# Will this change to a Trainium2 kernel pass its check?

The kernel runs 3 model parts in a row (pythia410, gru, glmedge) on the 8 cores of one Trainium2 chip. It is written with Tile and Bass and kept as a source tree under src/, which a build step joins into one file. The check builds it, runs it in the instruction-level simulator with the race detector on, and compares the outputs with a reference. The source before the change passes.

## The change

~~~diff
--- a/src/common/consts.py
+++ b/src/common/consts.py
@@ -1,6 +1,6 @@
 from src.common.names import ALU, BF16, F32, FAR, P
 def table():
-    return [("ident", (P, P), BF16), ("ones", (P, P), BF16), ("avg", (P, P), BF16), ("mask", (P, 2, P), BF16), ("power", (P, 1), F32)]
+    return [("ident", (P, P), BF16), ("ones", (P, P), BF16), ("avg", (P, P), BF16), ("mask", (P, 2, P), BF16), ("power", (P, 1), F32), ("ident32", (P, P), F32)]
 def make(L, k):
     pool = L.pool
     g = pool.eng
--- a/src/common/norms.py
+++ b/src/common/norms.py
@@ -1,6 +1,20 @@
-from src.common.names import ALU
-def rsqrt(dve, pool, out, v, eps, power):
-    read = dve.mark(dve.eng.tensor_scalar(out, v, eps, None, op0=ALU.add))
-    pool.wait(read)
-    return read, pool.mark(pool.eng.tensor_tensor(out, out, power.to_broadcast(list(out.shape)), op=ALU.pow))
+from src.common.names import ALU, P
+from src.common.pe import chain
+def power(L, k, col, v, eps):
+    dve, pool, n = L.dve, L.pool, v.shape[0]
+    a = dve.mark(dve.eng.tensor_scalar(col, v, eps, None, op0=ALU.add))
+    pool.wait(k.ready, a)
+    return pool.mark(pool.eng.tensor_tensor(col, col, k.power[0:n, :], op=ALU.pow))
+def inverse_root(L, k, ring, tiles, n, eps, col):
+    pe, blocks = L.pe, [(at, min(P, n - at)) for at in range(0, n, P)]
+    bank, done = ring.take(pe), []
+    for j, (at, rows) in enumerate(blocks):
+        v = bank.f32(2)[0:rows, j:j + 1]
+        L.dve.wait(pe.mark(chain(pe, v, [(t[:, at:at + rows], k.avg[:, 0:1]) for t in tiles])))
+        done.append(power(L, k, col[0:rows, j:j + 1], v, eps))
+    yield 0.3
+    pe.wait(*done, k.wide_in)
+    for j, (at, rows) in enumerate(blocks):
+        ins = pe.eng.matmul(bank.f32(n)[:, at:at + rows], col[0:rows, j:j + 1].to_broadcast([rows, P]), k.ident32[0:rows, 0:rows], start=True, stop=True)
+    return bank, pe.mark(ins)
 
--- a/src/glmedge/attend.py
+++ b/src/glmedge/attend.py
@@ -21,9 +21,9 @@
     yield 0.7
     m.s = bank = ring.take(pe)
     s = bank.t[0:BG, 0:257]
-    pe.wait(a, pr)
+    pe.wait(a, pr, k.wide_in)
     for j in range(2):
-        pe.eng.transpose(s[:, j * P:(j + 1) * P], m.sT[:, j, :], m.ident32[:])
+        pe.eng.transpose(s[:, j * P:(j + 1) * P], m.sT[:, j, :], k.ident32[:])
     m.s_in = pe.mark(pe.eng.matmul(s[:, 256:257], m.pr[:].rearrange("p b g -> p (b g)"), m.one[:], start=True, stop=True))
     yield 0.7
 def soft(L, m, k, ring):
--- a/src/glmedge/plan.py
+++ b/src/glmedge/plan.py
@@ -4,9 +4,9 @@
 BG = B * G
 def early():
     return [("wkv", (P, KT, 256), BF16), ("kT", (P, B, 2, P), BF16), ("vc", (P, B, 2, P), BF16), ("kc", (P, 2, 4, 2, P), BF16, (0, 3)), ("csb", (P, 2), BF16),
-            ("csf", (P, 2), F32), ("swap", (P, 64, 2), BF16), ("rt", (P, P), BF16), ("sel", (BG, B), BF16), ("one", (P, 1), F32), ("ident32", (P, P), F32),
+            ("csf", (P, 2), F32), ("swap", (P, 64, 2), BF16), ("rt", (P, P), BF16), ("sel", (BG, B), BF16), ("one", (P, 1), F32),
             ("yg", (P, CORES, 48), BF16), ("y", (P, CORES, B), BF16), ("sqy", (P, CORES, B), BF16), ("h", (P, KT, B), BF16),
-            ("rs", (P, B), F32), ("qkv", (P, 6, B), BF16), ("qT", (P, B, G), BF16), ("kn", (P, B), BF16), ("vn", (B, P), BF16),
+            ("rs", (P, 2), F32), ("root", (P, B), F32), ("qkv", (P, 6, B), BF16), ("qT", (P, B, G), BF16), ("kn", (P, B), BF16), ("vn", (B, P), BF16),
             ("pr", (P, B, G), F32), ("mx", (BG, 2), F32), ("den", (BG, 2), F32),
             ("pn", (BG, B), BF16), ("pT", (P, 2, BG), BF16), ("pnT", (B, BG), BF16),
             ("mixb", (P, G, B), BF16), ("y2T", (P, 2, 48), BF16)]
--- a/src/glmedge/prepare.py
+++ b/src/glmedge/prepare.py
@@ -17,7 +17,6 @@
     dve = L.dve
     e = dve.eng
     dve.wait(*m.cs_in, m.swap_in, k.ready)
-    e.tensor_copy(m.ident32[:], k.ident[:])
     a = dve.mark(e.tensor_copy(m.csf[:], m.csb[:]))
     dve.wait(a)
     a = dve.mark(e.tensor_scalar(m.rt[:], m.swap[:].rearrange("p i r -> p (i r)"), m.csf[:, 1:2], None, op0=ALU.mult))
--- a/src/glmedge/project.py
+++ b/src/glmedge/project.py
@@ -1,5 +1,5 @@
 from src.common.names import ALU, BF16, CORES, P, bass
-from src.common.norms import rsqrt
+from src.common.norms import inverse_root
 from src.common.pe import chain
 from src.glmedge.config import B, EPS, G, KT
 def rms(L, m, v, k, ring, pid, yg_in):
@@ -12,13 +12,12 @@
     for i in range(2):
         ins = dve.eng.tensor_tensor(m.h[:, 8 * i:8 * i + 8, :], m.y[:], v.f32("e_g_a", 8 * i, 8).unsqueeze(2).to_broadcast([P, 8, B]), op=ALU.mult)
     m.h_in = dve.mark(ins)
-    bank = ring.take(pe)
     pe.wait(a)
-    a = pe.mark(chain(pe, bank.f32(B), [(k.avg[:], m.sqy[:, i, :]) for i in range(CORES)]))
-    dve.wait(a)
-    read, m.rs_in = rsqrt(dve, L.pool, m.rs[:], bank.f32(B), EPS, k.power[:])
-    bank.free = (read,)
-    yield 0.3
+    root, r = yield from inverse_root(L, k, ring, [m.sqy[:, i, :] for i in range(CORES)], B, EPS, m.rs)
+    act.wait(r)
+    m.root_in = act.mark(act.eng.copy(m.root[:], root.f32(B)))
+    root.free = (m.root_in,)
+    yield 0.1
 def project(L, m, ring):
     pe, dve = L.pe, L.dve
     bank = ring.take(pe)
@@ -28,8 +27,8 @@
         pe.wait(m.h_in, *(m.wkv_in if c > 3 else m.wq_in))
         a = pe.mark(chain(pe, out[:, c, :], [(w[:, i, :], m.h[:, i, :]) for i in range(KT)]))
         yield 0.45
-    dve.wait(a, m.rs_in)
-    m.qkv_in = dve.mark(dve.eng.tensor_tensor(m.qkv[:], out, m.rs[:].unsqueeze(1).to_broadcast([P, 6, B]), op=ALU.mult))
+    dve.wait(a, m.root_in)
+    m.qkv_in = dve.mark(dve.eng.tensor_tensor(m.qkv[:], out, m.root[:].unsqueeze(1).to_broadcast([P, 6, B]), op=ALU.mult))
     bank.free = (m.qkv_in,)
     yield 0.0
 def rotate(L, m, k, ring):
--- a/src/gru/mlp.py
+++ b/src/gru/mlp.py
@@ -1,5 +1,5 @@
 from src.common.names import ACT, ALU, P
-from src.common.norms import rsqrt
+from src.common.norms import inverse_root
 from src.common.pe import chain, turn
 from src.gru.config import B, EPS, KT
 def project(L, m, v, ring, X, odd, s0, s1):
@@ -7,7 +7,7 @@
     bank = ring.take(pe)
     pe.wait(m.h_in[s1], *m.wo_in)
     done = pe.mark(chain(pe, bank.f32(s1 - s0, B), [(m.wo[:, i, :], m.hT[:, s0 + 1:s1 + 1, i, :]) for i in range(KT)]))
-    x, x1 = odd.rearrange("p c t -> p (c t)")[:, cols], m.rs[:, 0, 0:n]
+    x, x1 = odd.rearrange("p c t -> p (c t)")[:, cols], m.x1[:, 0:n]
     dve.wait(done, v.ready)
     a = dve.mark(dve.eng.scalar_tensor_tensor(m.x1h[:, cols], bank.f32(n), v.f32("g_b_o"), x, op0=ALU.add, op1=ALU.add))
     b = dve.mark(dve.eng.scalar_tensor_tensor(x1, bank.f32(n), v.f32("g_b_o"), x, op0=ALU.add, op1=ALU.add))
@@ -39,21 +39,20 @@
         ins = chain(pe, out[:, u, :], [(m.wup[:, i, u * P:(u + 1) * P], m.cc[:, i, 0:n]) for i in range(KT)])
     done = pe.mark(ins)
     yield 16 * (0.004 + n * 0.00047)
-    other = ring.take(pe)
     pe.wait(m.sq_in)
-    a = pe.mark(chain(pe, other.f32(n), [(k.avg[:], m.sq[:, i, 0:n]) for i in range(KT)]))
-    dve.wait(a)
-    read, r = rsqrt(dve, L.pool, m.rs[:, 1, 0:n], other.f32(n), EPS, k.power[:])
-    other.free = (read,)
+    root, r = yield from inverse_root(L, k, ring, [m.sq[:, i, :] for i in range(KT)], n, EPS, m.rs)
+    act.wait(r, m.x1_in[s0])
+    r = act.mark(act.eng.copy(m.x1[:, 0:n], root.f32(n)))
+    root.free = (r,)
     dve.wait(r, done)
-    a = dve.mark(dve.eng.tensor_tensor(out, out, m.rs[:, 1, 0:n].unsqueeze(1).to_broadcast([P, 2, n]), op=ALU.mult))
+    a = dve.mark(dve.eng.tensor_tensor(out, out, m.x1[:, 0:n].unsqueeze(1).to_broadcast([P, 2, n]), op=ALU.mult))
     act.wait(a, m.hid_sent)
     for u in range(2):
         ins = act.eng.activation(m.hid[:, u * n:u * n + n], out[:, u, :], ACT.Relu, bias=m.bup[:, u:u + 1])
     a = act.mark(ins)
     bank.free = (a,)
     m.hg_in, m.hid_sent = X.hid.gather(m.hg[:, :, 0:2 * n], m.hid[:, 0:2 * n], "R p x -> S p R x", a)
-    yield 8 * (0.004 + n * 0.00047)
+    yield n * 0.0022
 def narrow(L, m, k, ring, X, Q, y1d, s0, s1):
     pe, act, n = L.pe, L.act, (s1 - s0) * B
     blocks = [(at, min(P, n - at)) for at in range(0, n, P)]
--- a/src/gru/plan.py
+++ b/src/gru/plan.py
@@ -7,7 +7,7 @@
             ("wdn", (P, 2 * KT, P), BF16), ("bcol", (P, 3, B), BF16), ("h0", (B, 9, P), BF16), ("hT", (P, STEPS + 1, KT, B), BF16),
             ("th", (P, 2 * B), F32), ("mine", (P, 2, B), BF16), *gates, ("bup", (P, 2), F32),
             ("x1h", (P, STEPS * B), BF16), ("x1l", (P, STEPS * B), BF16), ("xa", (P, KT, MOST), BF16), ("cc", (P, KT, MOST), BF16),
-            ("sq", (P, KT, MOST), BF16), ("rs", (P, 2, MOST), F32), ("hid", (P, 2 * MOST), BF16), ("hg", (P, CORES, 2 * MOST), BF16),
+            ("sq", (P, KT, MOST), BF16), ("x1", (P, MOST), F32), ("rs", (P, 2), F32), ("hid", (P, 2 * MOST), BF16), ("hg", (P, CORES, 2 * MOST), BF16),
             ("brow", (1, P), BF16), ("yT", (P, 48), BF16), ("rows", (P, 2, P), BF16)]
 def place(arena, at):
     t, end = arena.table("g", table(), at)
--- a/src/pythia410/ln.py
+++ b/src/pythia410/ln.py
@@ -1,4 +1,5 @@
 from src.common.names import ALU, BF16, P
+from src.common.norms import power
 from src.common.pe import turn
 from src.pythia410.config import EPS, KT, D
 def norm(L, m, k, ring, X, j):
@@ -11,12 +12,7 @@
     dve.wait(a)
     a = dve.mark(e.bn_aggr(m.mv[0:n, j, :], m.st[0:n, j].rearrange("p a s -> p (a s)")))
     dve.wait(a)
-    a = dve.mark(e.tensor_scalar(m.rs[0:n, j:j + 1], m.mv[0:n, j, 1:2], EPS, None, op0=ALU.add))
-    dve.wait(a)
-    a = dve.mark(e.reciprocal(m.rs[0:n, j:j + 1], m.rs[0:n, j:j + 1]))
-    act.wait(a)
-    a = act.mark(act.eng.sqrt(m.rs[0:n, j:j + 1], m.rs[0:n, j:j + 1]))
-    dve.wait(a)
+    dve.wait(power(L, k, m.rs[0:n, j:j + 1], m.mv[0:n, j, 1:2], EPS))
     a = dve.mark(e.tensor_scalar(m.xh[0:n, j, :], x, m.mv[0:n, j, 0:1], m.rs[0:n, j:j + 1], op0=ALU.subtract, op1=ALU.mult))
     yield 0.0
     bank = ring.take(pe)
@@ -30,9 +26,7 @@
         m.xs_in[c] = act.mark(act.eng.copy(m.xs[:, c], tx[:, :, 32 * i:32 * i + 32]))
     bank.free = (m.xs_in[c],)
     yield 0.3
-def warm(L, m, k, ring):
-    L.act.wait(k.ready)
-    L.act.eng.sqrt(m.mx[:, 0, 0, 0:1], k.ones[:, 0:1])
+def warm(L, k, ring):
     bank = ring.take(L.pe)
     L.pe.wait(k.ready)
     for _ in range(12):
--- a/src/pythia410/plan.py
+++ b/src/pythia410/plan.py
@@ -2,13 +2,13 @@
 from src.common.names import BF16, CORES, F32, P
 from src.pythia410.config import CH, CHUNKS, D, KT, NT, T
 def front():
-    return [("land", (P, 3, CORES, KT, 32), BF16, (0, 3)), ("xT1", (P, KT, CH), BF16, (0, 3)), ("xT0", (P, KT, CH), BF16), ("wqkv", (P, 3, KT, P), BF16), ("wup", (P, KT, 512), BF16), ("xb", (P, 2, 2, CH), BF16), ("sq", (P, 2, 2, CH), BF16), ("tn", (P, 2, 2, CH), BF16)]
+    return [("land", (P, 3, CORES, KT, 32), BF16, (0, 3)), ("xT1", (P, KT, CH), BF16, (0, 3)), ("xT0", (P, KT, CH), BF16), ("wqkv", (P, 3, KT, P), BF16), ("wup", (P, KT, 512), BF16)]
 def back():
     return [("bqkv", (P, 6, 64), F32), ("brow", (1, 3, P), BF16), ("bup", (P, 4), F32), ("bout", (P, 1), F32),
             ("vecb", (P, 38), BF16), ("vec", (P, 38), F32), ("cs", (P, 2, 8, NT), BF16), ("st", (P, 2, 2, 6), F32), ("mv", (P, 2, 2), F32), ("rs", (P, 2), F32), 
             ("fr", (P, 2, 4, 16), F32), ("m4", (P, 2, 4, 4, 8), F32), ("qb", (P, 2, 4, 64), BF16),
             ("wdn", (P, 4, D), BF16), ("wo", (P, D), BF16), ("qk", (66, 4, T), BF16), ("va", (P, NT, 2, 65), BF16),
-            ("mx", (P, 2, 2, 4), F32), ("nm", (P, 2, 2), BF16), ("xs", (P, CHUNKS, KT, 32), BF16, (0, 4)), ("pT", (P, 4, NT, P), BF16, (1, 5)), ("rc", (P, 2, 2), F32),
+            ("mx", (P, 2, 2, 4), F32), ("idle", (P, 1), F32), ("nm", (P, 2, 2), BF16), ("xs", (P, CHUNKS, KT, 32), BF16, (0, 4)), ("pT", (P, 4, NT, P), BF16, (1, 5)), ("rc", (P, 2, 2), F32),
             ("mix", (P, 2, 2, 64), BF16), ("mixT", (P, 2, CH), BF16), ("hid", (P, 2, 4, CH), BF16),
             ("part", (P, CORES, CH), BF16, (1, 5)), ("recv", (P, CORES, CH), BF16),
             ("xc", (P, NT, P), BF16), ("y0T", (P, CH), BF16), ("odd", (P, 4, P), BF16), ("rowsT", (P, 2, P), BF16),
@@ -23,7 +23,7 @@
     m.xT = [m.xT0, m.xT1]
     m.xh_done, m.x_in, m.xs_in, m.land_in, m.xT_in, m.xT_done, m.vec_in = {}, {}, {}, {}, {}, {}, {}
     m.qb_free, m.qk_in, m.v_in, m.nm_in, m.nm_free, m.pT_in, m.pT_free = [None] * 2, {}, {}, {}, [None] * 2, {}, [None] * 4
-    m.mix_free, m.mixT_in, m.mixT_free, m.xb_free, m.hid_in, m.hid_free = [None] * 2, {}, [None] * 2, [None] * 2, {}, [None] * 2
+    m.mix_free, m.mixT_in, m.mixT_free, m.hid_in, m.hid_free = [None] * 2, {}, [None] * 2, {}, [None] * 2
     m.part_in, m.part_sent, m.mix_in, m.recv_in, m.y_read, m.rows_sent, m.xg_in = {}, None, {}, {}, None, (), {}
     return m, mid, end
 
--- a/src/pythia410/prepare.py
+++ b/src/pythia410/prepare.py
@@ -5,6 +5,7 @@
 def constants(L, m, k):
     m.ones_in = L.pool.mark(L.pool.eng.memset(m.va[:, :, :, 64:65], 1.0))
     L.act.wait(k.ready)
+    k.wide_in = L.act.mark(L.act.eng.copy(k.ident32[:], k.ident[:]))
     for h in range(2):
         ins = L.act.eng.copy(m.qk[64:66, 2 + h, :], k.ident[64:66, 64 + h:65 + h].to_broadcast([2, T]))
     m.pick_in = L.act.mark(ins)
@@ -46,7 +47,5 @@
     b = dve.mark(dve.eng.tensor_tensor(m.bup[:], out, m.vec[:, 32:36], op=ALU.add))
     dve.eng.tensor_tensor(m.bout[:], m.vec[:, 36:37], m.vec[:, 37:38], op=ALU.add)
     bank.free = (b,)
-    dve.wait(b)
-    dve.eng.tensor_scalar(m.bup[:], m.bup[:], 0.5, None, op0=ALU.mult)
     m.wup_ready = fold(dve, [m.wup[:, j, :] for j in range(KT)], m.vec[:, 16:16 + KT], a, ready)
 
--- a/src/pythia410/up.py
+++ b/src/pythia410/up.py
@@ -1,35 +1,16 @@
-from math import pi, sqrt
-from src.common.names import ACT, ALU
+from src.common.names import ACT
 from src.common.pe import chain
 from src.pythia410.config import CH, KT
-A = sqrt(2 / pi)
-def up(L, m, ring, c):
-    pe, act, dve = L.pe, L.act, L.dve
-    for hh in range(2):
+def up(L, m, k, ring, c):
+    pe, act = L.pe, L.act
+    for h in range(4):
         bank = ring.take(pe)
-        s = bank.f32(2, CH)
         pe.wait(m.xT_in[c], m.wup_ready)
-        for a in range(2):
-            h = 2 * hh + a
-            ins = chain(pe, s[:, a, :], [(m.wup[:, i, h:512:4], m.xT[c % 2][:, i, :]) for i in range(KT)])
-            if a == 0:
-                yield 1.0
-        done = pe.mark(ins)
-        m.xT_done[c] = done
-        y, q, t = m.xb[:, hh], m.sq[:, hh], m.tn[:, hh]
-        act.wait(done, m.xb_free[hh])
-        for f, o in ((ACT.Identity, y), (ACT.Square, q)):
-            for a in range(2):
-                ins = act.eng.activation(o[:, a, :], s[:, a, :], f, bias=m.bup[:, 2 * hh + a:2 * hh + a + 1], scale=0.5)
-        e = act.mark(ins)
-        bank.free = (e,)
-        dve.wait(e)
-        x = dve.mark(dve.eng.tensor_scalar(q, q, 8 * 0.044715 * A, 2 * A, op0=ALU.mult, op1=ALU.add))
-        dve.wait(x)
-        x = dve.mark(dve.eng.tensor_tensor(q, q, y, op=ALU.mult))
-        act.wait(x)
-        x = act.mark(act.eng.activation(t, q, ACT.Tanh))
-        dve.wait(x, m.hid_free[c % 2])
-        m.xb_free[hh] = m.hid_in[c] = dve.mark(dve.eng.scalar_tensor_tensor(m.hid[:, c % 2, 2 * hh:2 * hh + 2, :], t, 1.0, y, op0=ALU.add, op1=ALU.mult))
+        m.xT_done[c] = pe.mark(chain(pe, bank.f32(CH), [(m.wup[:, i, h:512:4], m.xT[c % 2][:, i, :]) for i in range(KT)]))
+        act.wait(m.xT_done[c], m.hid_free[c % 2])
+        m.hid_in[c] = act.mark(act.eng.activation(m.hid[:, c % 2, h, :], bank.f32(CH), ACT.Gelu_apprx_tanh, bias=m.bup[:, h:h + 1]))
+        bank.free = (m.hid_in[c],)
+        if h == 3:
+            act.eng.activation(m.idle[:], k.ones[:, 0:1], ACT.Exp)
         yield 1.0
 
--- a/src/schedule.py
+++ b/src/schedule.py
@@ -22,10 +22,10 @@
     loads.vectors(p, S, w.pi, 0)
     loads.biases(p, S, w.pi)
     loads.qkv_weights(p, Q, w.pi)
+    loads.angles(p, S, w.pi)
+    loads.vectors(p, S, w.pi, 1)
     loads.up_weights(p, S, w.pi)
-    loads.vectors(p, S, w.pi, 1)
-    loads.angles(p, S, w.pi)
-    warm(L, p, k, ring)
+    warm(L, k, ring)
     run(norm(L, p, k, ring, w.X, 0))
     send(p, w.X, 0)
 def prepares(w):
@@ -51,14 +51,16 @@
     yield from e_prepare.rotation(L, e, k)
 def fronts(w):
     L, p, k, ring = w.L, w.p, w.k, w.ring
-    yield from spread(L, p, 0)
     for c in range(5):
         yield from qkv(L, p, k, ring, c)
-        yield from up(L, p, ring, c)
-        if c < 4:
-            yield from spread(L, p, c + 1)
         for t in (2 * c, 2 * c + 1):
             yield from attend.peaks(L, p, k, ring, t)
+def spreads(w):
+    for c in range(5):
+        yield from spread(w.L, w.p, c)
+def ups(w):
+    for c in range(5):
+        yield from up(w.L, w.p, w.k, w.ring, c)
 def backs(w):
     L, p, k, ring = w.L, w.p, w.k, w.ring
     for c in range(5):
@@ -115,24 +117,27 @@
     e_loads.values(e, S, w.ei)
     yield 0.0
     for q in range(6):
+        if q == 4:
+            e_loads.q_weights(e, S, w.ei, p.xT_in[4], p.xT_done[3])
+            yield 0.0
         e_loads.keys(e, S, w.ei, q)
         if q:
             yield 0.0
-    e_loads.q_weights(e, S, w.ei, p.xT_in[4], p.xT_done[3])
-    yield 0.0
     e_loads.out_weights(e, S, w.ei, p.xT_done[4])
     yield 0.0
 ORDER = (
-    ("PNPPOFPTTFFLNLFF FFFF F FFFF",
-     "FLO BB F BBBB FF BBBB FFBFF F BBBBBBBBB",
-     "FFFF O F BB F L BBBB FF CT BBBB L FFBCFF BBBBBBBBB",
-     "GGGGG F FFFFFFFF FC BB FT GGR KL M BBBBBBBB FF KL BBBB R O FFBCRFFR GGGGG BBBBBBBBB R",
-     "F FFFFFFFF R GGR BB C BBBB KL BBBB KL BBBB GGGR GG BCR BBBBBBBBB R L"),
-    ("FF GG C FF C FFRRFFL GGGGG FFFFFF R FFFFFF R BB EKR GG EEK BBBBBB EEEEE BBBBBB R",),
-    ("R BBBB E B EE BBBB R E BBBBB R E R EE C EEE C R",),
+    ("PNPPOXPTTFFLNLXUUFFUU FFFF",
+     "FLO BB F BBBB UU FF BBBBB UUX BBBBBBBBB",
+     "FFFF O F BB F L BBBB UU FF CT BBBBB UUC L BBBBBBBBB",
+     "GGGGG X FFFFFFFF FC BB FT GGR KL M BBBBBBBB FF KL UU BBBB R O BCUU RR GGGGGR BBBBBBBBB R",
+     "X FFFFFFFF L R GGR BB C BBBB KL BBBB KL BBBB GGGR GG BCR BBBBBBBBB R",
+     "FF R GG C FF UUUU"),
+    ("CL RR GGGGG FFFFFF R FFFFFF R BB EKR EGG RK EEEE BBBBBB EEE BBBBBB RR",
+     "BBBB E B EE BBBB"),
+    ("R E BBBBB RR E R EE C EEE C R",),
 )
 def parts(w):
-    chains = dict(P=prepares(w), N=norm(w.L, w.p, w.k, w.ring, w.X, 1), F=fronts(w), B=backs(w), C=close(w), T=late_sends(w), O=others(w), G=gru_steps(w), R=gru_rows(w),
+    chains = dict(P=prepares(w), N=norm(w.L, w.p, w.k, w.ring, w.X, 1), F=fronts(w), U=ups(w), X=spreads(w), B=backs(w), C=close(w), T=late_sends(w), O=others(w), G=gru_steps(w), R=gru_rows(w),
                   M=g_prepare.mlp(w.L, w.g, w.v, w.ring), K=glm_keys(w), E=glm(w), L=later_loads(w))
     rows = [*w.y0d[0:3], w.y1d[0]], [w.y0d[3], *w.y1d[1:3]], [w.y0d[4], w.y1d[3], w.y2d]
     begin(w)
~~~

## Review

The diff replaces rsqrt by inverse_root, which writes col from columns made on PE, one per block of at most P rows, and shrinks m.rs in src/gru/plan.py to (P, 2). This look asks where rs, MOST, rsqrt, ident32, wide_in and Ring stand in src, so that sizes and users of the changed tiles can be listed.

~~~text
$ grep -rnE '\brs\b|MOST|rsqrt|ident32|wide_in|x1_in|Ring|class .*ank|xb_free|rs_in' src
src/main.py:6:from src.common.banks import Ring, all_banks
src/main.py:42:        w.ring, w.g.banks = Ring(banks[0:6]), banks[6:8]
src/gru/config.py:4:MOST = 192
src/gru/mlp.py:2:from src.common.norms import rsqrt
src/gru/mlp.py:10:    x, x1 = odd.rearrange("p c t -> p (c t)")[:, cols], m.rs[:, 0, 0:n]
src/gru/mlp.py:16:    m.x1_in[s0] = dve.mark(dve.eng.tensor_tensor(m.x1l[:, cols], x1, m.x1h[:, cols], op=ALU.subtract))
src/gru/mlp.py:46:    read, r = rsqrt(dve, L.pool, m.rs[:, 1, 0:n], other.f32(n), EPS, k.power[:])
src/gru/mlp.py:49:    a = dve.mark(dve.eng.tensor_tensor(out, out, m.rs[:, 1, 0:n].unsqueeze(1).to_broadcast([P, 2, n]), op=ALU.mult))
src/gru/mlp.py:62:    pe.wait(m.x1_in[s0], m.brow_in, k.ready, *m.wdn_in)
src/gru/plan.py:3:from src.gru.config import B, KT, MOST, STEPS
src/gru/plan.py:9:            ("x1h", (P, STEPS * B), BF16), ("x1l", (P, STEPS * B), BF16), ("xa", (P, KT, MOST), BF16), ("cc", (P, KT, MOST), BF16),
src/gru/plan.py:10:            ("sq", (P, KT, MOST), BF16), ("rs", (P, 2, MOST), F32), ("hid", (P, 2 * MOST), BF16), ("hg", (P, CORES, 2 * MOST), BF16),
src/gru/plan.py:16:    m.hid_sent, m.rows_sent, m.x1_in = None, (), {}
src/common/banks.py:2:class Bank:
src/common/banks.py:19:class Ring:
src/common/norms.py:2:def rsqrt(dve, pool, out, v, eps, power):
src/pythia410/plan.py:8:            ("vecb", (P, 38), BF16), ("vec", (P, 38), F32), ("cs", (P, 2, 8, NT), BF16), ("st", (P, 2, 2, 6), F32), ("mv", (P, 2, 2), F32), ("rs", (P, 2), F32), 
src/pythia410/plan.py:26:    m.mix_free, m.mixT_in, m.mixT_free, m.xb_free, m.hid_in, m.hid_free = [None] * 2, {}, [None] * 2, [None] * 2, {}, [None] * 2
src/pythia410/ln.py:14:    a = dve.mark(e.tensor_scalar(m.rs[0:n, j:j + 1], m.mv[0:n, j, 1:2], EPS, None, op0=ALU.add))
src/pythia410/ln.py:16:    a = dve.mark(e.reciprocal(m.rs[0:n, j:j + 1], m.rs[0:n, j:j + 1]))
src/pythia410/ln.py:18:    a = act.mark(act.eng.sqrt(m.rs[0:n, j:j + 1], m.rs[0:n, j:j + 1]))
src/pythia410/ln.py:20:    a = dve.mark(e.tensor_scalar(m.xh[0:n, j, :], x, m.mv[0:n, j, 0:1], m.rs[0:n, j:j + 1], op0=ALU.subtract, op1=ALU.mult))
src/pythia410/up.py:20:        act.wait(done, m.xb_free[hh])
src/pythia410/up.py:33:        m.xb_free[hh] = m.hid_in[c] = dve.mark(dve.eng.scalar_tensor_tensor(m.hid[:, c % 2, 2 * hh:2 * hh + 2, :], t, 1.0, y, op0=ALU.add, op1=ALU.mult))
src/glmedge/project.py:2:from src.common.norms import rsqrt
src/glmedge/project.py:19:    read, m.rs_in = rsqrt(dve, L.pool, m.rs[:], bank.f32(B), EPS, k.power[:])
src/glmedge/project.py:31:    dve.wait(a, m.rs_in)
src/glmedge/project.py:32:    m.qkv_in = dve.mark(dve.eng.tensor_tensor(m.qkv[:], out, m.rs[:].unsqueeze(1).to_broadcast([P, 6, B]), op=ALU.mult))
src/glmedge/plan.py:7:            ("csf", (P, 2), F32), ("swap", (P, 64, 2), BF16), ("rt", (P, P), BF16), ("sel", (BG, B), BF16), ("one", (P, 1), F32), ("ident32", (P, P), F32),
src/glmedge/plan.py:9:            ("rs", (P, B), F32), ("qkv", (P, 6, B), BF16), ("qT", (P, B, G), BF16), ("kn", (P, B), BF16), ("vn", (B, P), BF16),
src/glmedge/prepare.py:20:    e.tensor_copy(m.ident32[:], k.ident[:])
src/glmedge/attend.py:26:        pe.eng.transpose(s[:, j * P:(j + 1) * P], m.sT[:, j, :], m.ident32[:])
~~~

The grep put MOST = 192 in src/gru/config.py line 4, Bank and Ring in src/common/banks.py, and w.ring on banks[0:6] in src/main.py line 42. inverse_root takes a bank and yields before its last matmuls, and the bank is freed only afterwards. How does the ring hand out a bank, and what does it wait for?

~~~text
$ cat -n src/common/banks.py | sed -n '1,45p'
1	from src.common.names import F32, P
2	class Bank:
3	    def __init__(self, tensor):
4	        self.t, self.free = tensor, ()
5	    def f32(self, *shape):
6	        return self._view(self.t[:, :], shape)
7	    def bf16(self, dtype, *shape):
8	        return self._view(self.t[:, :].bitcast(dtype), shape)
9	    @staticmethod
10	    def _view(ap, shape):
11	        n = 1
12	        for k in shape:
13	            n *= k
14	        ap = ap[:, 0:n]
15	        if len(shape) == 1:
16	            return ap
17	        names = " ".join(f"d{i}" for i in range(len(shape)))
18	        return ap.rearrange(f"p ({names}) -> p {names}", **{f"d{i}": k for i, k in enumerate(shape)})
19	class Ring:
20	    def __init__(self, banks):
21	        self.banks, self.k = banks, 0
22	    def take(self, pe):
23	        for _ in self.banks:
24	            bank = self.banks[self.k % len(self.banks)]
25	            self.k += 1
26	            if bank.free is not None:
27	                pe.wait(*bank.free)
28	                bank.free = None
29	                return bank
30	        raise RuntimeError("every bank is held")
31	def all_banks(nc, stack):
32	    return [Bank(stack.enter_context(nc.psum_tensor(f"bank{k}", [P, 512], F32))) for k in range(8)]
~~~

The grep showed rs, x1 and x1_in used in src/gru/mlp.py at lines 10, 16, 46, 49 and 62. The diff there lets the root land in m.x1 instead of a separate half of m.rs. Who reads and writes x1 in project, widen and narrow?

~~~text
$ cat -n src/gru/mlp.py | sed -n '1,80p'
1	from src.common.names import ACT, ALU, P
2	from src.common.norms import rsqrt
3	from src.common.pe import chain, turn
4	from src.gru.config import B, EPS, KT
5	def project(L, m, v, ring, X, odd, s0, s1):
6	    pe, dve, n, cols = L.pe, L.dve, (s1 - s0) * B, slice(s0 * B, s1 * B)
7	    bank = ring.take(pe)
8	    pe.wait(m.h_in[s1], *m.wo_in)
9	    done = pe.mark(chain(pe, bank.f32(s1 - s0, B), [(m.wo[:, i, :], m.hT[:, s0 + 1:s1 + 1, i, :]) for i in range(KT)]))
10	    x, x1 = odd.rearrange("p c t -> p (c t)")[:, cols], m.rs[:, 0, 0:n]
11	    dve.wait(done, v.ready)
12	    a = dve.mark(dve.eng.scalar_tensor_tensor(m.x1h[:, cols], bank.f32(n), v.f32("g_b_o"), x, op0=ALU.add, op1=ALU.add))
13	    b = dve.mark(dve.eng.scalar_tensor_tensor(x1, bank.f32(n), v.f32("g_b_o"), x, op0=ALU.add, op1=ALU.add))
14	    bank.free = (b,)
15	    dve.wait(b)
16	    m.x1_in[s0] = dve.mark(dve.eng.tensor_tensor(m.x1l[:, cols], x1, m.x1h[:, cols], op=ALU.subtract))
17	    m.xa_in, _ = X.x1.gather(m.xa[:, :, 0:n], m.x1h[:, cols], "R p t -> S p R t", a)
18	    yield 8 * (0.004 + n * 0.00047)
19	def center(L, m, k, ring, s0, s1):
20	    pe, act, dve, n = L.pe, L.act, L.dve, (s1 - s0) * B
21	    bank = ring.take(pe)
22	    pe.wait(m.xa_in, k.ready)
23	    a = pe.mark(chain(pe, bank.f32(n), [(k.avg[:], m.xa[:, i, 0:n]) for i in range(KT)]))
24	    dve.wait(a)
25	    m.c_in = []
26	    for half in (slice(0, KT // 2), slice(KT // 2, KT)):
27	        c = m.cc[:, half, 0:n]
28	        m.c_in.append(dve.mark(dve.eng.tensor_tensor(c, m.xa[:, half, 0:n], bank.f32(n).unsqueeze(1).to_broadcast([P, KT // 2, n]), op=ALU.subtract)))
29	        act.wait(m.c_in[-1])
30	        m.sq_in = act.mark(act.eng.square(m.sq[:, half, 0:n], c))
31	    bank.free = (m.c_in[-1],)
32	    yield 8 * (0.004 + n * 0.00047)
33	def widen(L, m, k, ring, X, s0, s1):
34	    pe, act, dve, n = L.pe, L.act, L.dve, (s1 - s0) * B
35	    bank = ring.take(pe)
36	    pe.wait(*m.c_in, m.wup_ready)
37	    out = bank.f32(2, n)
38	    for u in range(2):
39	        ins = chain(pe, out[:, u, :], [(m.wup[:, i, u * P:(u + 1) * P], m.cc[:, i, 0:n]) for i in range(KT)])
40	    done = pe.mark(ins)
41	    yield 16 * (0.004 + n * 0.00047)
42	    other = ring.take(pe)
43	    pe.wait(m.sq_in)
44	    a = pe.mark(chain(pe, other.f32(n), [(k.avg[:], m.sq[:, i, 0:n]) for i in range(KT)]))
45	    dve.wait(a)
46	    read, r = rsqrt(dve, L.pool, m.rs[:, 1, 0:n], other.f32(n), EPS, k.power[:])
47	    other.free = (read,)
48	    dve.wait(r, done)
49	    a = dve.mark(dve.eng.tensor_tensor(out, out, m.rs[:, 1, 0:n].unsqueeze(1).to_broadcast([P, 2, n]), op=ALU.mult))
50	    act.wait(a, m.hid_sent)
51	    for u in range(2):
52	        ins = act.eng.activation(m.hid[:, u * n:u * n + n], out[:, u, :], ACT.Relu, bias=m.bup[:, u:u + 1])
53	    a = act.mark(ins)
54	    bank.free = (a,)
55	    m.hg_in, m.hid_sent = X.hid.gather(m.hg[:, :, 0:2 * n], m.hid[:, 0:2 * n], "R p x -> S p R x", a)
56	    yield 8 * (0.004 + n * 0.00047)
57	def narrow(L, m, k, ring, X, Q, y1d, s0, s1):
58	    pe, act, n = L.pe, L.act, (s1 - s0) * B
59	    blocks = [(at, min(P, n - at)) for at in range(0, n, P)]
60	    bank = ring.take(pe)
61	    out = [bank.f32(2, P)[0:rows, j, :] for j, (_, rows) in enumerate(blocks)]
62	    pe.wait(m.x1_in[s0], m.brow_in, k.ready, *m.wdn_in)
63	    for j, (at, rows) in enumerate(blocks):
64	        t = slice(s0 * B + at, s0 * B + at + rows)
65	        chain(pe, out[j], [(k.ones[0:1, 0:rows], m.brow[:]), (m.x1h[:, t], k.ident[:]), (m.x1l[:, t], k.ident[:])], first=(j == 0), last=False)
66	    pe.wait(m.hg_in)
67	    for j, (at, rows) in reversed(list(enumerate(blocks))):
68	        a = pe.mark(chain(pe, out[j], [(m.hg[:, i // 2, i % 2 * n + at:i % 2 * n + at + rows], m.wdn[:, i, :]) for i in range(2 * KT)], first=False, last=(j == 0)))
69	    act.wait(a, *m.rows_sent)
70	    for j, (_, rows) in enumerate(blocks):
71	        m.y1_in = act.mark(act.eng.copy(m.rows[0:rows, j, :], out[j]))
72	    bank.free = (m.y1_in,)
73	    m.rows_sent = []
74	    for j, (at, rows) in enumerate(blocks):
75	        dst, src = y1d[at:at + rows, :].rearrange("p (r c) -> p r c", c=P), m.rows[0:rows, j, :]
76	        m.rows_sent += [Q.store(dst[:, 0, :], src, m.y1_in), X.first.send(("y1", "y1b")[j], lambda rank, dst=dst: dst[:, rank, :], src, m.y1_in)]
77	    yield len(blocks) * 16 * 0.066
78	def first(L, m, k, ring, X, yg):
79	    pe, dve = L.pe, L.dve
80	    bank = ring.take(pe)
~~~

Ring.take skips a held bank and waits only on free; in mlp.py project and widen share x1 and act now waits on r and x1_in[s0]. The diff splits F into F, U and X and rewrites ORDER. What do the chains of src/schedule.py hold, and does gru_rows keep project and widen in sequence?

~~~text
$ cat -n src/schedule.py | sed -n '14,93p'
14	from src.pythia410.ln import norm, send, spread, warm
15	from src.pythia410.qkv import qkv
16	from src.pythia410.total import total
17	from src.pythia410.up import up
18	def begin(w):
19	    L, S, Q, k, p, ring = w.L, w.S, w.Q, w.k, w.p, w.ring
20	    loads.tokens(p, (S, Q), w.pi, w.pid, 0)
21	    loads.tokens(p, (S,), w.pi, w.pid, 1)
22	    loads.vectors(p, S, w.pi, 0)
23	    loads.biases(p, S, w.pi)
24	    loads.qkv_weights(p, Q, w.pi)
25	    loads.up_weights(p, S, w.pi)
26	    loads.vectors(p, S, w.pi, 1)
27	    loads.angles(p, S, w.pi)
28	    warm(L, p, k, ring)
29	    run(norm(L, p, k, ring, w.X, 0))
30	    send(p, w.X, 0)
31	def prepares(w):
32	    L, k, p, ring = w.L, w.k, w.p, w.ring
33	    prepare.constants(L, p, k)
34	    yield 0.0
35	    prepare.qkv(L, p, k, ring)
36	    yield 0.0
37	    prepare.angles(L, p, k, ring)
38	    yield 0.0
39	    prepare.up(L, p, ring)
40	    yield 0.0
41	def others(w):
42	    L, k, v, g, e = w.L, w.k, w.v, w.g, w.e
43	    g_loads.vectors(v, w.S, w.gi, w.pid)
44	    e_loads.vectors(v, w.S, w.ei)
45	    yield 0.0
46	    e_prepare.tables(L, e)
47	    e_loads.angles(e, w.S, w.ei)
48	    yield 0.0
49	    v.turn(L, w.ring.take(L.pe), k.ident, k.ready)
50	    yield from g_prepare.state(L, g, v, k, w.ring)
51	    yield from e_prepare.rotation(L, e, k)
52	def fronts(w):
53	    L, p, k, ring = w.L, w.p, w.k, w.ring
54	    yield from spread(L, p, 0)
55	    for c in range(5):
56	        yield from qkv(L, p, k, ring, c)
57	        yield from up(L, p, ring, c)
58	        if c < 4:
59	            yield from spread(L, p, c + 1)
60	        for t in (2 * c, 2 * c + 1):
61	            yield from attend.peaks(L, p, k, ring, t)
62	def backs(w):
63	    L, p, k, ring = w.L, w.p, w.k, w.ring
64	    for c in range(5):
65	        for f in (attend.shift, attend.weights, attend.mix):
66	            for t in (2 * c, 2 * c + 1):
67	                yield from f(L, p, k, ring, t)
68	        yield from attend.turn_mix(L, p, k, ring, c)
69	        yield from down(L, p, ring, w.X, c)
70	def late_sends(w):
71	    for c in range(1, 5):
72	        send(w.p, w.X, c, w.p.recv_in[c - 3] if c > 2 else w.p.land_in[0])
73	        yield 0.0
74	def close(w):
75	    for c in range(5):
76	        yield from total(w.L, w.p, w.k, w.ring, w.X, w.Q, c, w.y0d)
77	def gru_steps(w):
78	    for c in range(4):
79	        yield from steps.drive(w.L, w.g, w.k, w.p.xg, w.p.xg_in, c)
80	        for s in (2 * c, 2 * c + 1):
81	            yield from steps.step(w.L, w.g, w.X, s)
82	def gru_rows(w):
83	    L, g, k, ring = w.L, w.g, w.k, w.ring
84	    for n, (s0, s1) in enumerate(GROUPS):
85	        yield from g_mlp.project(L, g, w.v, ring, w.X, w.p.odd, s0, s1)
86	        yield from g_mlp.center(L, g, k, ring, s0, s1)
87	        yield from g_mlp.widen(L, g, k, ring, w.X, s0, s1)
88	        yield from g_mlp.narrow(L, g, k, ring, w.X, w.Q, w.y1d[n], s0, s1)
89	        if n == 0:
90	            yield from g_mlp.first(L, g, k, ring, w.X, w.e.yg[:])
91	def glm_keys(w):
92	    for q in range(6):
93	        yield from e_prepare.keys(w.L, w.e, w.k, w.ring, q)
~~~

The previous read covers schedule.py up to line 93; the diff changes ORDER and the parts after line 115. How does parts walk the ORDER letters?

~~~text
$ cat -n src/schedule.py | sed -n '94,170p'
94	def glm(w):
95	    L, e, k, ring = w.L, w.e, w.k, w.ring
96	    yield from e_project.rms(L, e, w.v, k, ring, w.pid, w.g.yg_in)
97	    yield from e_project.project(L, e, ring)
98	    yield from e_project.rotate(L, e, k, ring)
99	    yield from e_attend.scores(L, e, k, ring)
100	    yield from e_attend.soft(L, e, k, ring)
101	    yield from e_attend.mix(L, e, ring, w.X)
102	    yield from output(L, e, k, ring, w.X, w.Q, w.pid, w.y2d)
103	def later_loads(w):
104	    S, p, g, e = w.S, w.p, w.g, w.e
105	    S.longest, S.ahead = 512, 3
106	    S.lane.wait(p.land_in[0])
107	    loads.down_weights(p, S, w.pi)
108	    yield 0.0
109	    g_loads.recurrent(g, S, w.gi, w.pid)
110	    yield 0.0
111	    loads.columns(p, S, w.pi, w.pid)
112	    g_loads.mlp(g, S, w.gi)
113	    yield 0.0
114	    e_loads.kv_weights(e, S, w.ei)
115	    e_loads.values(e, S, w.ei)
116	    yield 0.0
117	    for q in range(6):
118	        e_loads.keys(e, S, w.ei, q)
119	        if q:
120	            yield 0.0
121	    e_loads.q_weights(e, S, w.ei, p.xT_in[4], p.xT_done[3])
122	    yield 0.0
123	    e_loads.out_weights(e, S, w.ei, p.xT_done[4])
124	    yield 0.0
125	ORDER = (
126	    ("PNPPOFPTTFFLNLFF FFFF F FFFF",
127	     "FLO BB F BBBB FF BBBB FFBFF F BBBBBBBBB",
128	     "FFFF O F BB F L BBBB FF CT BBBB L FFBCFF BBBBBBBBB",
129	     "GGGGG F FFFFFFFF FC BB FT GGR KL M BBBBBBBB FF KL BBBB R O FFBCRFFR GGGGG BBBBBBBBB R",
130	     "F FFFFFFFF R GGR BB C BBBB KL BBBB KL BBBB GGGR GG BCR BBBBBBBBB R L"),
131	    ("FF GG C FF C FFRRFFL GGGGG FFFFFF R FFFFFF R BB EKR GG EEK BBBBBB EEEEE BBBBBB R",),
132	    ("R BBBB E B EE BBBB R E BBBBB R E R EE C EEE C R",),
133	)
134	def parts(w):
135	    chains = dict(P=prepares(w), N=norm(w.L, w.p, w.k, w.ring, w.X, 1), F=fronts(w), B=backs(w), C=close(w), T=late_sends(w), O=others(w), G=gru_steps(w), R=gru_rows(w),
136	                  M=g_prepare.mlp(w.L, w.g, w.v, w.ring), K=glm_keys(w), E=glm(w), L=later_loads(w))
137	    rows = [*w.y0d[0:3], w.y1d[0]], [w.y0d[3], *w.y1d[1:3]], [w.y0d[4], w.y1d[3], w.y2d]
138	    begin(w)
139	    for lines, done in zip(ORDER, rows, strict=True):
140	        play(chains, *lines)
141	        yield done
~~~

gru_rows emits project, center, widen and narrow in sequence. Open hazards: xT[c%2] and hid[c%2] reuse when U and X run apart from F; arena offsets after xb, sq and tn go; held banks. Which lines of src/pythia410 set or wait on the xT, hid, land and xs marks?

~~~text
$ grep -rnE 'xT_done|xT_in|hid_in|hid_free|land_in|xs_in|^def (qkv|spread|peaks|down|up|shift|weights|mix|turn_mix|total|send)|qk_in\[|v_in\[' src/pythia410
src/pythia410/down.py:4:def down(L, m, ring, X, c):
src/pythia410/down.py:9:        pe.wait(m.mixT_in[c], m.hid_in[c], *m.wdn_in)
src/pythia410/down.py:20:    m.mixT_free[r] = m.hid_free[r] = b
src/pythia410/down.py:21:    m.recv_in[c], m.part_sent = X.part.swap(m.recv[:], m.part[:], "R p S t -> S p R t", m.part_in[c], m.xg_in.get(c - 1))
src/pythia410/total.py:4:def total(L, m, k, ring, X, Q, c, y0d):
src/pythia410/total.py:8:    pe.wait(m.xc_in, m.recv_in[c])
src/pythia410/plan.py:24:    m.xh_done, m.x_in, m.xs_in, m.land_in, m.xT_in, m.xT_done, m.vec_in = {}, {}, {}, {}, {}, {}, {}
src/pythia410/plan.py:26:    m.mix_free, m.mixT_in, m.mixT_free, m.xb_free, m.hid_in, m.hid_free = [None] * 2, {}, [None] * 2, [None] * 2, {}, [None] * 2
src/pythia410/ln.py:30:        m.xs_in[c] = act.mark(act.eng.copy(m.xs[:, c], tx[:, :, 32 * i:32 * i + 32]))
src/pythia410/ln.py:31:    bank.free = (m.xs_in[c],)
src/pythia410/ln.py:41:def send(m, X, c, *after):
src/pythia410/ln.py:42:    m.land_in[c], _ = X.xhat.gather(m.land[:, c % 3], m.xs[:, c], "R p k t -> S p R k t", m.xs_in[c], *after)
src/pythia410/ln.py:43:def spread(L, m, c):
src/pythia410/ln.py:45:    dve.wait(m.land_in[c], m.xT_done.get(c - 2))
src/pythia410/ln.py:47:    m.xT_in[c] = dve.mark(dve.eng.tensor_copy(dst, m.land[:, c % 3]))
src/pythia410/up.py:6:def up(L, m, ring, c):
src/pythia410/up.py:11:        pe.wait(m.xT_in[c], m.wup_ready)
src/pythia410/up.py:18:        m.xT_done[c] = done
src/pythia410/up.py:32:        dve.wait(x, m.hid_free[c % 2])
src/pythia410/up.py:33:        m.xb_free[hh] = m.hid_in[c] = dve.mark(dve.eng.scalar_tensor_tensor(m.hid[:, c % 2, 2 * hh:2 * hh + 2, :], t, 1.0, y, op0=ALU.add, op1=ALU.mult))
src/pythia410/prepare.py:23:def qkv(L, m, k, ring):
src/pythia410/prepare.py:35:def up(L, m, ring):
src/pythia410/loads.py:14:def qkv_weights(m, stream, i):
src/pythia410/loads.py:16:def up_weights(m, stream, i):
src/pythia410/loads.py:18:def down_weights(m, stream, i):
src/pythia410/attend.py:4:def peaks(L, m, k, ring, t):
src/pythia410/attend.py:13:            pe.wait(m.qk_in[t])
src/pythia410/attend.py:29:def shift(L, m, k, ring, t):
src/pythia410/attend.py:39:def weights(L, m, k, ring, t):
src/pythia410/attend.py:57:def mix(L, m, k, ring, t):
src/pythia410/attend.py:63:        pe.wait(m.pT_in[slot], m.v_in[t], m.ones_in)
src/pythia410/attend.py:76:def turn_mix(L, m, k, ring, c):
src/pythia410/attend.py:85:    m.mixT_in[c] = dve.mark(dve.eng.tensor_copy(m.mixT[:, c % 2, :], out.rearrange("p j t -> p (j t)")))
src/pythia410/attend.py:86:    bank.free = (m.mixT_in[c],)
src/pythia410/qkv.py:5:def qkv(L, m, k, ring, c):
src/pythia410/qkv.py:11:        pe.wait(m.xT_in[c], m.wqkv_ready)
src/pythia410/qkv.py:17:        m.v_in[t] = dve.mark(add(m.va[:, t, :, 0:64], s[:, 4:6, :], m.bqkv[:, 4:6, :], op=ALU.add))
src/pythia410/qkv.py:18:        bank.free = (m.v_in[t],)
src/pythia410/qkv.py:30:        m.qk_in[t] = act.mark(act.eng.copy(m.qk[0:64, :, t * P:(t + 1) * P], tq[0:64]))
src/pythia410/qkv.py:31:        bank.free = (m.qk_in[t],)
~~~

The grep for marks runs over src/pythia410; the other side is the yields that the ORDER letters step over. qkv is imported from src/pythia410/qkv.py by line 15 of schedule.py and holds F's first stretch. Which marks does qkv wait on and set, and how many yields does one pass make?

~~~text
$ cat -n src/pythia410/qkv.py | sed -n '1,70p'
1	from src.common.names import ALU, BF16, P
2	from src.common.pe import chain, turn
3	from src.pythia410.config import KT
4	from src.pythia410.rope import rope
5	def qkv(L, m, k, ring, c):
6	    pe, act, dve = L.pe, L.act, L.dve
7	    add, ready = dve.eng.tensor_tensor, []
8	    for j in range(2):
9	        t = 2 * c + j
10	        bank = ring.take(pe)
11	        pe.wait(m.xT_in[c], m.wqkv_ready)
12	        a = pe.mark(chain(pe, bank.f32(3, P), [(m.xT[c % 2][:, i, j * P:(j + 1) * P], m.wqkv[:, :, i, :]) for i in range(KT)]))
13	        s = bank.f32(6, 64)
14	        dve.wait(a, m.qb_free[j], m.bqkv_in)
15	        r = dve.mark(add(m.fr[:, j], s[:, 0:4, 0:16], m.bqkv[:, 0:4, 0:16], op=ALU.add))
16	        q = dve.mark(add(m.qb[:, j, :, 16:64], s[:, 0:4, 16:64], m.bqkv[:, 0:4, 16:64], op=ALU.add))
17	        m.v_in[t] = dve.mark(add(m.va[:, t, :, 0:64], s[:, 4:6, :], m.bqkv[:, 4:6, :], op=ALU.add))
18	        bank.free = (m.v_in[t],)
19	        ready.append((q, rope(L.pool, m, t, j, r)))
20	        yield 1.5
21	    for j in range(2):
22	        t = 2 * c + j
23	        bank = ring.take(pe)
24	        pe.wait(*ready[j])
25	        tq = bank.bf16(BF16, 4, P)
26	        for i in range(4):
27	            ins = turn(pe, tq[0:64, i, :], m.qb[:, j, i, :], k.ident)
28	        m.qb_free[j] = b = pe.mark(ins)
29	        act.wait(b)
30	        m.qk_in[t] = act.mark(act.eng.copy(m.qk[0:64, :, t * P:(t + 1) * P], tq[0:64]))
31	        bank.free = (m.qk_in[t],)
32	        yield 0.25
~~~

spread waits on xT_done[c-2]; qkv sets no xT_done and yields 4 times, and down line 20 sets hid_free. Stepping the new ORDER, up(0) and up(1) end before X reaches spread(2) and spread(3). The offset hazard is open: what lies where xb, sq and tn were, and where do the glm and gru tables start?

~~~text
$ grep -rnE 'arena|place\(|def (front|back|early|late|table)|Arena|mid\b|GROUPS =|^B, |\bB = |STEPS =|CHUNKS|"wq"|"wo"|\("[a-z]+[A-Za-z0-9]*", \(P, [^)]*\), BF16, \(' src
src/main.py:5:from src.common.arena import SIZE, Arena
src/main.py:33:    with nc.sbuf_tensor("arena", [P, SIZE // 2], BF16), ExitStack() as stack:
src/main.py:34:        A = Arena(nc, base)
src/main.py:37:        w.p, _, at = p_plan.place(A, at)
src/main.py:38:        w.g, at = g_plan.place(A, at)
src/main.py:39:        w.e, at = e_plan.place(A, at)
src/main.py:40:        print("arena end", at, "of", SIZE)
src/gru/config.py:3:GROUPS = ((0, 1), (1, 3), (3, 5), (5, 8))
src/gru/plan.py:4:def table():
src/gru/plan.py:6:    return [("win", (P, KT, 3, P), BF16), ("wbk", (P, KT, 3, P), BF16), ("wo", (P, KT, P), BF16), ("wup", (P, KT, 2 * P), BF16),
src/gru/plan.py:12:def place(arena, at):
src/gru/plan.py:13:    t, end = arena.table("g", table(), at)
src/schedule.py:52:def fronts(w):
src/schedule.py:62:def backs(w):
src/schedule.py:70:def late_sends(w):
src/schedule.py:103:def later_loads(w):
src/common/arena.py:4:class Arena:
src/common/arena.py:7:    def place(self, name, shape, dtype, at, life):
src/common/arena.py:18:    def table(self, prefix, rows, at, life=(0, 9)):
src/common/arena.py:21:            out[name] = self.place(f"{prefix}_{name}", shape, dtype, at, own[0] if own else life)
src/common/weave.py:6:    for letter in "".join(lines).replace(" ", ""):
src/common/consts.py:2:def table():
src/common/vectors.py:4:def table():
src/pythia410/config.py:5:CHUNKS = T // CH
src/pythia410/plan.py:3:from src.pythia410.config import CH, CHUNKS, D, KT, NT, T
src/pythia410/plan.py:4:def front():
src/pythia410/plan.py:5:    return [("land", (P, 3, CORES, KT, 32), BF16, (0, 3)), ("xT1", (P, KT, CH), BF16, (0, 3)), ("xT0", (P, KT, CH), BF16), ("wqkv", (P, 3, KT, P), BF16), ("wup", (P, KT, 512), BF16), ("xb", (P, 2, 2, CH), BF16), ("sq", (P, 2, 2, CH), BF16), ("tn", (P, 2, 2, CH), BF16)]
src/pythia410/plan.py:6:def back():
src/pythia410/plan.py:10:            ("wdn", (P, 4, D), BF16), ("wo", (P, D), BF16), ("qk", (66, 4, T), BF16), ("va", (P, NT, 2, 65), BF16),
src/pythia410/plan.py:11:            ("mx", (P, 2, 2, 4), F32), ("nm", (P, 2, 2), BF16), ("xs", (P, CHUNKS, KT, 32), BF16, (0, 4)), ("pT", (P, 4, NT, P), BF16, (1, 5)), ("rc", (P, 2, 2), F32),
src/pythia410/plan.py:13:            ("part", (P, CORES, CH), BF16, (1, 5)), ("recv", (P, CORES, CH), BF16),
src/pythia410/plan.py:16:def place(arena, at):
src/pythia410/plan.py:17:    f, mid = arena.table("p", front(), at, (0, 4))
src/pythia410/plan.py:18:    b, end = arena.table("p", back(), mid, (0, 5))
src/pythia410/plan.py:19:    b["csr"] = arena.place("p_csr", (NT, 2, 1024), BF16, at=arena.at("p_part"), life=(0, 0))
src/pythia410/plan.py:21:        b[name] = arena.place("p_" + name, (P, 2, D), BF16, at=arena.at("p_pT") + 4096 * n, life=(0, 0))
src/pythia410/plan.py:28:    return m, mid, end
src/build.py:3:The modules import each other as usual, by full path: "from src.common.arena import place", "from src.common import arena".
src/build.py:20:    return SRC.parent / (module.replace(".", "/") + ".py")
src/build.py:47:        self.prefix = "" if name == "src.main" else name.removeprefix("src.").replace(".", "_") + "__"
(55 lines in all)
~~~

The grep gave GROUPS in src/gru/config.py line 3, the front tables with life (0, 4), and e placed last by src/main.py line 39. The front loses xb, sq and tn, so everything behind moves down. Which glm tiles lie by address on which pythia tiles?

~~~text
$ cat -n src/glmedge/plan.py | sed -n '1,45p'
1	from types import SimpleNamespace
2	from src.common.names import BF16, CORES, F32, P
3	from src.glmedge.config import B, G, KT
4	BG = B * G
5	def early():
6	    return [("wkv", (P, KT, 256), BF16), ("kT", (P, B, 2, P), BF16), ("vc", (P, B, 2, P), BF16), ("kc", (P, 2, 4, 2, P), BF16, (0, 3)), ("csb", (P, 2), BF16),
7	            ("csf", (P, 2), F32), ("swap", (P, 64, 2), BF16), ("rt", (P, P), BF16), ("sel", (BG, B), BF16), ("one", (P, 1), F32), ("ident32", (P, P), F32),
8	            ("yg", (P, CORES, 48), BF16), ("y", (P, CORES, B), BF16), ("sqy", (P, CORES, B), BF16), ("h", (P, KT, B), BF16),
9	            ("rs", (P, B), F32), ("qkv", (P, 6, B), BF16), ("qT", (P, B, G), BF16), ("kn", (P, B), BF16), ("vn", (B, P), BF16),
10	            ("pr", (P, B, G), F32), ("mx", (BG, 2), F32), ("den", (BG, 2), F32),
11	            ("pn", (BG, B), BF16), ("pT", (P, 2, BG), BF16), ("pnT", (B, BG), BF16),
12	            ("mixb", (P, G, B), BF16), ("y2T", (P, 2, 48), BF16)]
13	def place(arena, at):
14	    t, end = arena.table("e", early(), at)
15	    u, _ = arena.table("e", [("sT", (P, 2, BG), F32), ("p", (BG, 257), F32), ("pb", (BG, 257), BF16), ("mixg", (P, CORES, BG), BF16)],
16	                          arena.at("e_kc"), (4, 9))
17	    t |= u
18	    t["y2b"] = arena.place("e_y2b", (48, 256), BF16, arena.at("p_xs"), (5, 9))
19	    t["wq"] = arena.place("e_wq", (P, KT, 512), BF16, arena.at("p_land"), (4, 9))
20	    t["wo"] = arena.place("e_wo", (P, KT, 256), BF16, arena.at("p_wup"), (5, 9))
21	    m = SimpleNamespace(**t)
22	    m.kc_in, m.kc_free, m.kT_in, m.y2_sent = {}, [None] * 2, [], ()
23	    return m, end
~~~

plan.py lines 18-20 place wq at p_land and wo at p_wup by name, so both follow those tiles. Still open: with GROUPS (5, 8) inverse_root makes two columns in one bank, and DVE reads column 0 while PE starts column 1. What do the docs say of start in a shared bank and of such reads?

~~~text
$ grep -rnE 'zero.region|pending|start=True|accumulation group|same bank|2 ?K(i)?B|stride.0 .*(lhsT|stationary|weights)|stationary.*(broadcast|stride)' docs
(library or docs, not printed)
~~~

docs/trainium-docs/memories/02-psum.md says in line 13 that start=True resets the written bits of a zero region and leaves its data, but in line 11 that a PE write and a DVE read in one bank and quadrant at one time collide. The open side is the checker: do lines of lib/concourse track PSUM accesses by bank, or refuse reads of an open group?

~~~text
$ grep -rnE '[Cc]ollision|COLLISION|psum.*(race|conflict|overlap|granular)|(race|conflict|granular).*(psum|PSUM|bank)|same.*(psum|PSUM).*bank|zero_region|group.*(still )?open|pending.*(psum|zero)' lib/concourse
(library or docs, not printed)
~~~

The grep pointed to lib/concourse/race_detector.pyi line 48, which speaks of the PSUM collision. Does the detector count a PE write of column 1 and a DVE read of column 0 in one bank and quadrant as a race when no wait orders them?

~~~text
$ cat -n lib/concourse/race_detector.pyi | sed -n '20,99p'
(library or docs, not printed)
~~~

Yes: race_detector.pyi lines 44 to 49 describe a conflict where two engines use one bank and one quadrant of 32 partitions without an order between them, reads included, whatever the bytes. inverse_root does this for GROUPS (5, 8). The question left for the check: does the detector report the column 0 read against the column 1 chain?

## Verdict

1. The change turns the root into columns made on PE, raised on DVE and Pool, and spread by PE; it also splits F into F, U and X and moves tiles.
2. xT and hid: spread waits on xT_done[c-2] (ln.py line 45). In the new ORDER, up(c-2) has all four U steps before that X. up waits on hid_free, set at down.py line 20. Closed, given that down(c-2) ends early enough; its yields were not read.
3. Memory: wq and wo follow p_land and p_wup by name (glmedge/plan.py lines 19-20), with the waits kept. x1 and rs are reused in gru_rows order, with DVE waiting on ACT. Closed.
4. Still open, likely harmless: how many banks are held at once, and a broadcast lhsT.
5. PSUM: before, widen ran one chain into other, DVE waited for it, and the bank was freed on that read. Now GROUPS (5, 8) give blocks of 128 and 64 rows. Block 0's chain is marked and DVE reads column 0 on partitions 0-127. PE goes straight on to block 1's chain, writing column 1 on partitions 0-63 of the same bank. The wait on done comes only after both blocks.
6. This weighs most: race_detector.pyi lines 44-49 make such unordered use of a bank and quadrant a conflict, even on different bytes. Nothing orders the DVE read and the PE write, so it fires as a data race.

Forecast: data race.

## The check

~~~text
tile_stack_pythia410_gru_glmedge.py: 40 modules, 1312 lines
E   concourse.bass_interp.WorkerRaceCondition: Worker process crashed during simulation: 2 (exit code 1), 3 (exit code 1), 4 (exit code 1), 5 (exit code 1), 6 (exit code 1), 7 (exit code 1), 8 (exit code 1)
E   Worker 2 raised bass_rust.PsumBankConflict: PSUM bank conflict (core 1): DVE READ(bank3) and the earlier PE WRITE(bank3) both use PSUM bank 3, partitions 0-31, and nothing orders them: the earlier instruction is PE instruction #1682 and engine DVE is only synchronized with PE instructions through #1674. Two engines may not access one 2048-byte PSUM bank within the same 32-partition quadrant at the same time, reads included and whether or not their bytes overlap (here partitions 0-63 on PE and 0-127 on DVE): the bank is one single-ported RAM per partition and the hardware does not arbitrate. On trn2 the NEFF runs to completion and NRT reports TRAINIUM_NC_ERROR_TYPE_PSUM_COLLISION (NRT_EXEC_COMPLETED_WITH_ERR, code 1004), a colliding read can return corrupted data and a colliding Activation or DVE write is mostly dropped; measured for every pairing of a PE write, an Activation read or write and a DVE read or write in one block, clean across quadrants and across banks. Order the two with a semaphore wait, or put them on different banks. (neuron-cc's scheduler fences such pairs, in a
E   Prior Instruction I-11774 :  PE Matmult out=[dt.float32@bank3_set+1:[[512, 64], [1, 1]]] in=[dt.bfloat16@timed_kernel/k_avg_103_set:[[128, 128], [1, 1]], dt.bfloat16@timed_kernel/g_sq_173_set+1472:[[1536, 128], [1, 64]]] start_tensor_calc=False stop_tensor_calc=True tile_size=(128, 64) tile_position=(0, 0)  update:S[lane_pe]++1 layer=timed_kernel
E   Current Instruction I-11764 : DVE TensorScalarPtr wait:S[lane_pe]>=233 out=[dt.float32@timed_kernel/g_rs_175_set:[[2, 128], [1, 1]]] in=[dt.float32@bank3_set:[[512, 128], [1, 1]], 0.00001] op0=AluOpType.add reverse0=False op1=AluOpType.bypass reverse1=False apply_transpose=False is_tensor_scalar_addr=False is_scalar_tensor_tensor=False is_tensor_tensor_scan=False negate_second_output=False  update:S[lane_dve]++1 layer=timed_kernel
E   Prior WRITE AP: PhysicalAccessPattern(ap=[[512, 64], [1, 1]], offset=1, dtype=dt.float32, dynamic_ap_info=None, memref='bank3', memsetref='bank3_set', shape_register=None, bass_ap=None)
E   Current READ AP: PhysicalAccessPattern(ap=[[512, 128], [1, 1]], offset=0, dtype=dt.float32, dynamic_ap_info=None, memref='bank3', memsetref='bank3_set', shape_register=None, bass_ap=None)
E   Prior Instruction Traceback:
E     File "test_sim_stack_pythia410_gru_glmedge.py", line 1161, in test_tile_stack_pythia410_gru_glmedge
E       _rtest()
E     File "test_sim_stack_pythia410_gru_glmedge.py", line 867, in test_tile_stack_pythia410_gru_glmedge
E       _ret = tile_stack_pythia410_gru_glmedge_kernel(tc, ins, outs)
E     File "src/main.py:44, in tile_stack_pythia410_gru_glmedge_kernel
E       store(tc, w, schedule__parts(w), tensors)
E     File "src/main.py:63, in store
E       rows = next(parts)
E     File "src/schedule.py:145, in schedule__parts
E       common_weave__play(chains, *lines)
E     File "src/common/weave.py:7, in common_weave__play
E       if next(chains[letter], None) is None:
E     File "src/schedule.py:89, in schedule__gru_rows
E       yield from gru_mlp__widen(L, g, k, ring, w.X, s0, s1)
E     File "src/gru/mlp.py:43, in gru_mlp__widen
E       root, r = yield from common_norms__inverse_root(L, k, ring, [m.sq[:, i, :] for i in range(gru_config__KT)], n, gru_config__EPS, m.rs)
E     File "src/common/norms.py:13, in common_norms__inverse_root
E       L.dve.wait(pe.mark(common_pe__chain(pe, v, [(t[:, at:at + rows], k.avg[:, 0:1]) for t in tiles])))
E     File "src/common/pe.py:3, in common_pe__chain
E       ins = pe.eng.matmul(out, w, x, start=(first and i == 0), stop=(last and i == len(pairs) - 1))
E   Current Instruction Traceback:
E     File "test_sim_stack_pythia410_gru_glmedge.py", line 1161, in test_tile_stack_pythia410_gru_glmedge
E       _rtest()
E     File "test_sim_stack_pythia410_gru_glmedge.py", line 867, in test_tile_stack_pythia410_gru_glmedge
E       _ret = tile_stack_pythia410_gru_glmedge_kernel(tc, ins, outs)
E     File "src/main.py:44, in tile_stack_pythia410_gru_glmedge_kernel
E       store(tc, w, schedule__parts(w), tensors)
E     File "src/main.py:63, in store
E       rows = next(parts)
E     File "src/schedule.py:145, in schedule__parts
E       common_weave__play(chains, *lines)
E     File "src/common/weave.py:7, in common_weave__play
E       if next(chains[letter], None) is None:
...
E       done.append(common_norms__power(L, k, col[0:rows, j:j + 1], v, eps))
E     File "src/common/norms.py:5, in common_norms__power
E       a = dve.mark(dve.eng.tensor_scalar(col, v, eps, None, op0=common_names__ALU.add))
E   (The other workers' errors are in this exception's `raised`, and on stderr.)
1 failed
~~~

## Finding the cause

The check answered yes: PsumBankConflict, DVE reading bank3 on partitions 0-127 while PE instruction 1682 wrote 0-63, with DVE synchronised only through 1674. What are the exact lines in src/common/norms.py from the first loop to the waits before the last matmuls?

~~~text
$ cat -n src/common/norms.py | sed -n '1,22p'
1	from src.common.names import ALU, P
2	from src.common.pe import chain
3	def power(L, k, col, v, eps):
4	    dve, pool, n = L.dve, L.pool, v.shape[0]
5	    a = dve.mark(dve.eng.tensor_scalar(col, v, eps, None, op0=ALU.add))
6	    pool.wait(k.ready, a)
7	    return pool.mark(pool.eng.tensor_tensor(col, col, k.power[0:n, :], op=ALU.pow))
8	def inverse_root(L, k, ring, tiles, n, eps, col):
9	    pe, blocks = L.pe, [(at, min(P, n - at)) for at in range(0, n, P)]
10	    bank, done = ring.take(pe), []
11	    for j, (at, rows) in enumerate(blocks):
12	        v = bank.f32(2)[0:rows, j:j + 1]
13	        L.dve.wait(pe.mark(chain(pe, v, [(t[:, at:at + rows], k.avg[:, 0:1]) for t in tiles])))
14	        done.append(power(L, k, col[0:rows, j:j + 1], v, eps))
15	    yield 0.3
16	    pe.wait(*done, k.wide_in)
17	    for j, (at, rows) in enumerate(blocks):
18	        ins = pe.eng.matmul(bank.f32(n)[:, at:at + rows], col[0:rows, j:j + 1].to_broadcast([rows, P]), k.ident32[0:rows, 0:rows], start=True, stop=True)
19	    return bank, pe.mark(ins)
~~~

The read gave lines 11 to 14 of src/common/norms.py: chain, mark, wait and power all stand inside one loop, so the second chain follows the first with no wait for the DVE read. Question for the run: does the kernel pass once both chains are ended before DVE reads the bank?

The message names a PsumBankConflict on bank3: PE instruction 1682, in the chain writing column 1 on partitions 0-63, and the DVE tensor_scalar reading column 0 on partitions 0-127, synchronised with PE only through 1674. In inverse_root (src/common/norms.py lines 11-14) each pass marks its chain, makes DVE wait for that mark and emits power. For GROUPS (5, 8), n is MOST = 192, so blocks of 128 and 64 rows share one bank. PE goes on to block 1's chain while DVE reads block 0's column; pe.wait(*done) on line 16 follows both. The change set this off by the per-block read at lines 13-14; the old widen ran one chain into other before its single read. The try ends both chains before the first read.

~~~diff
--- a/src/common/norms.py
+++ b/src/common/norms.py
@@ -9,9 +9,10 @@
     pe, blocks = L.pe, [(at, min(P, n - at)) for at in range(0, n, P)]
     bank, done = ring.take(pe), []
     for j, (at, rows) in enumerate(blocks):
-        v = bank.f32(2)[0:rows, j:j + 1]
-        L.dve.wait(pe.mark(chain(pe, v, [(t[:, at:at + rows], k.avg[:, 0:1]) for t in tiles])))
-        done.append(power(L, k, col[0:rows, j:j + 1], v, eps))
+        ins = chain(pe, bank.f32(2)[0:rows, j:j + 1], [(t[:, at:at + rows], k.avg[:, 0:1]) for t in tiles])
+    L.dve.wait(pe.mark(ins))
+    for j, (_, rows) in enumerate(blocks):
+        done.append(power(L, k, col[0:rows, j:j + 1], bank.f32(2)[0:rows, j:j + 1], eps))
     yield 0.3
     pe.wait(*done, k.wide_in)
     for j, (at, rows) in enumerate(blocks):
~~~

DVE will wait for the mark of the last chain, so no PE write to the bank is unordered with its reads, and the last matmuls still wait for the Pool marks. The bank conflict should be gone and the check likely passes; the rest of the change has not been run past this point.

~~~text
tile_stack_pythia410_gru_glmedge.py: 40 modules, 1313 lines
Relative error of output 0 in the simulator: 3.566e-03
Relative error of output 1 in the simulator: 4.819e-03
Relative error of output 2 in the simulator: 5.914e-03
1 passed
~~~

## Why

In src/common/norms.py the changed inverse_root put one column per block of rows into one PSUM bank. For GROUPS (5, 8), n is 192, giving blocks of 128 and 64 rows. DVE waited for block 0's chain and read column 0 on partitions 0-127; nothing ordered that read against PE's chain into column 1 on partitions 0-63. The failed check named a PsumBankConflict on bank3: PE instruction 1682, with DVE synchronised with PE only through 1674. The patch made DVE wait for the second chain's mark before either read; with only that loop changed, the check passed.

To carry away: two PE chains into one bank failed where DVE read the first result unordered with the second chain, and held where DVE waited for the last chain's mark before reading, as for the two chains into out in widen.

Read before the verdict: src/common/banks.py:1-45, src/gru/mlp.py:1-80, src/schedule.py:14-93, src/schedule.py:94-170, src/pythia410/qkv.py:1-70, src/glmedge/plan.py:1-45, lib/concourse/race_detector.pyi:20-99.
